# Will this change to a Trainium2 kernel pass its check?

The kernel runs 3 model parts in a row (loftr, wavlm, wan) on the 8 cores of one Trainium2 chip. It is written with Tile and Bass and kept as a source tree under src/, which a build step joins into one file. The check builds it, runs it in the instruction-level simulator with the race detector on, and compares the outputs with a reference. The source before the change passes.

## The change

~~~diff
--- a/src/common/lanes.py
+++ b/src/common/lanes.py
@@ -1,4 +1,5 @@
 from contextlib import contextmanager
+LN_EXP, GELU = "natural_log_exp_and_others", "gelu_apprx_tanh_and_others"
 class Lane:
     def __init__(self, tc, engine, name):
         self.e, self.sem, self.n, self.held = engine, tc.alloc_semaphore(name), 0, []
@@ -30,6 +31,8 @@
         if key not in self._me:
             self._me[key] = engine.partition_id()
         return self._me[key]
+    def table(self, name):
+        self.nc.scalar.preload_act_table_set(name)
     @contextmanager
     def section(self, name, extra=()):
         done = {}
--- a/src/loftr/front.py
+++ b/src/loftr/front.py
@@ -26,9 +26,9 @@
     s.small.up(nc.scalar.dma_start(out=t["l_bv"][0:1, :], in_=ins["loftr_b_v"].unsqueeze(0)), 16)
     s.small.holds(t["l_bias"], t["l_bv"], t["l_vrows"])
     s.rows.holds(t["l_vrows"])
-def later_loads(s, t, ins):
-    for name, src in (("wo", "w_o"), ("wup", "w_mup"), ("wdown", "w_mdown")):
-        s.halves(("l", name), t["l_" + name], ins["loftr_" + src])
+def later_loads(s, t, ins, names):
+    for name in names:
+        s.halves(("l", name), t["l_w" + name.lstrip("m")], ins["loftr_w_" + name])
 def tokens_in(h, s, k, t):
     nc, pe, dve = h.nc, h.pe, h.dve
     bank = h.bank[0]
--- a/src/loftr/layer.py
+++ b/src/loftr/layer.py
@@ -1,4 +1,5 @@
 from src.common import consts, vectors
+from src.common.lanes import GELU, LN_EXP
 from src.loftr import attend, close, front
 def _names(t, *names):
     return [t["l_" + n] for n in names]
@@ -8,6 +9,7 @@
         nc.gpsimd.memset(t["l_qbd"][:, :, :, :], 0.0)
         zeroed = h.pool.up(nc.gpsimd.memset(t["l_v1"][:, :, :], 1.0))
         front.loads(h, s, k, t, ins)
+        h.table(LN_EXP)
         h.dve.wait(*s.at["eye"])
         h.pe.wait(h.dve, consts.first(h, k))
         x = front.tokens_in(h, s, k, t)
@@ -40,6 +42,7 @@
         mixed = attend.mix(h, k, t, pa, pb)
         x1, x1b = close.project(h, k, t, mixed)
         have = close.second_norm(h, k, t, x1b)
+        h.table(GELU)
         y = close.feed_forward(h, k, t, have)
         h.pe.holds(*_names(t, "got", "sm", "v1", "qbd", "pa", "pb", "mix", "mixT", "x1b", "sq", "h", "hid", "wo", "wup", "wdown", "bias"), *h.bank)
         h.pe.holds(*(k[n] for n in ("ident", "ones", "pick80", "masked")))
--- a/src/schedule.py
+++ b/src/schedule.py
@@ -31,10 +31,11 @@
     y1_all = nc.dram_tensor("y1_all", [8, 64, 768], BF16)
     loftr.opening(h, s, k, l, ins)
     with s.block(h, "stream_loftr"):
-        loftr_front.later_loads(s, l, ins)
+        loftr_front.later_loads(s, l, ins, ("o", "mup"))
     wavlm.zeros(h, k, w)
     exchange.gather(tc, l["l_got"][:, :, :], l["l_send"][:, :])
-    with s.block(h, "stream_wavlm", small=s.late):
+    with s.block(h, "stream_wavlm", gate=l["l_got"], small=s.late):
+        loftr_front.later_loads(s, l, ins, ("mdown",))
         wavlm_loads.loads(s, w, ins)
         wavlm_loads.small_loads(h, s.late, nc.sync, k, w, ins)
         wan_loads.vector_rows(h, s.late, nc.sync, k["rows2"], ins)
@@ -47,44 +48,51 @@
     exchange.gather(tc, w["w_vg"][:, :, :], w["w_vs"][:, :])
     loftr.rows_out(h, k, l)
     with s.block(h, "stream_cross", gate=w["w_vg"], small=s.late):
-        wan_loads.late_small(h, s.late, nc.sync, n, ins)
-        wan_loads.cross_columns(s, n, ins)
         wavlm_loads.ffn_loads(s, w, ins)
         wan_loads.mod_columns(s, n, ins, 0)
+        wan_loads.mod_columns(s, n, ins, 1)
+        wan_loads.late_small(h, s.late, nc.sync, n, ins)
     wavlm.attention(h, s, k, w, l["l_y"], l["l_y"][:, :, 0:NA])
     exchange.gather(tc, flat(w["w_xg"]), flat3(w["w_nb"]))
-    wan.cross_sources(h, k, n)
-    with s.block(h, "stream_mod", gate=w["w_xg"]):
-        wan_loads.mod_columns(s, n, ins, 1)
+    wan.modulation(h, k, n)
+    exchange.gather(tc, n["n_modg"][:, :].rearrange("p (r c) -> p r c", r=8), n["n_msend"][:, :])
+    exchange.quiet_gather(tc, y0_all[:, :, :], l["l_ynat"][:, :], "R p f -> S R p f", w["w_xg"][:, :, :, :])
+    with s.block(h, "stream_slots", gate=w["w_xg"]):
         wan_loads.slot_columns(h, s, n, ins)
-    exchange.quiet_gather(tc, y0_all[:, :, :], l["l_ynat"][:, :], "R p f -> S R p f", w["w_xg"][:, :, :, :])
+        wan_loads.cross_columns(s, n, ins)
     wavlm.feed_forward(h, k, w)
     exchange.scatter(tc, flat(w["w_parts"]), flat(w["w_part"]))
-    exchange.gather(tc, n["n_kv2g"][:, :, :, :, :].rearrange("p t a r c -> p (t a) r c"), flat(n["n_kvs2"], "p t a c -> p (t a) c"), "R p j c -> S p j R c")
-    wan.modulation(h, k, n)
+    wan.spread(h, k, n)
+    wan.fold(h, n, range(0, 4))
+    wan.mem_columns(h, k, n)
     with s.block(h, "stream_o", gate=w["w_parts"]):
         wan_loads.square(s, n, ins, "o", range(0, 3))
     wavlm.finish(h, k, w)
     wan.input_norm(h, k, n, w)
-    exchange.gather(tc, n["n_modg"][:, :].rearrange("p (r c) -> p r c", r=8), n["n_msend"][:, :])
     exchange.gather(tc, flat(n["n_ng"]), flat3(n["n_wn"]))
-    wan.columns(h, k, n)
+    wan.fold(h, n, range(4, 6))
+    wan.cross_project(h, k, n)
     with s.block(h, "stream_cq", gate=n["n_ng"], small=s.late):
         wan_loads.rope_rows(h, s.late, nc.sync, n, ins)
         wan_loads.square(s, n, ins, "o", range(3, 4))
-        wan_loads.square(s, n, ins, "cq", range(0, 3))
-    wan.rope_tables(h, k, n)
+        wan_loads.square(s, n, ins, "cq", range(0, 2))
     wan.queries_keys(h, k, n)
     exchange.gather(tc, n["n_sg"][:, :], n["n_srow"][:, :], "R p f -> S (R p) f")
-    wan.cross_keys(h, k, n)
+    exchange.quiet_gather(
+        tc, n["n_kv2g"][:, :, :, :, :].rearrange("p t a r c -> p (t a) r c"), flat(n["n_kvs2"], "p t a c -> p (t a) c"),
+        "R p j c -> S p j R c", n["n_sg"][:, :])
+    wan.rope_tables(h, k, n)
     wan.values_rope(h, k, n)
+    with s.block(h, "stream_co", gate=n["n_sg"]):
+        wan_loads.square(s, n, ins, "cq", range(2, 4))
+        wan_loads.square(s, n, ins, "co", range(0, 2))
     wan.self_attention(h, k, n)
     exchange.scatter(tc, flat(n["n_recv"]), flat(n["n_send"]))
+    wan.cross_keys(h, k, n)
     wan.zeros(h, n)
     wavlm.rows_out(h, k, w)
-    with s.block(h, "stream_co", gate=n["n_recv"]):
-        wan_loads.square(s, n, ins, "cq", range(3, 4))
-        wan_loads.square(s, n, ins, "co", range(0, 4))
+    with s.block(h, "stream_ffn", gate=n["n_recv"]):
+        wan_loads.square(s, n, ins, "co", range(2, 4))
     wan.token_stages(h, k, n, w)
     with s.block(h, "stream_ffn"):
         wan_loads.feed_forward(s, n, ins)
--- a/src/wan/layer.py
+++ b/src/wan/layer.py
@@ -1,4 +1,5 @@
 from src.common import ffn
+from src.common.lanes import GELU, LN_EXP
 from src.wan import close, crosskv, mod, qkv, rope, selfatt, tokens
 from src.wan.config import B_UP, KA, KB, KT, QA, QB, UP_ROWS, UP_TILES
 def _names(t, *ns):
@@ -6,6 +7,7 @@
 def cond(h, k, t):
     with h.section("wan_cond"):
         mod.silu(h, k, t)
+        h.table(LN_EXP)
         h.act.holds(t["n_mods"], k["vecs2"])
         h.dve.holds(*_names(t, "sc", "mods"), k["vecs2"])
 def modulation(h, k, t):
@@ -13,24 +15,33 @@
         mod.columns(h, k, t, h.bank[7])
         h.pe.holds(*_names(t, "wmod", "sc"), h.bank[7])
         h.dve.holds(t["n_msend"], k["vecs2"], h.bank[7])
-def cross_sources(h, k, t):
+def mem_columns(h, k, t):
     with h.section("wan_mem"):
         crosskv.turn_mem(h, k, t, h.bank[0:3])
+        h.pe.holds(*_names(t, "mem", "memT"), k["ident"], *h.bank[0:3])
+        h.act.holds(t["n_memT"], h.bank[1])
+        h.dve.holds(t["n_memT"], h.bank[0], h.bank[2])
+def cross_project(h, k, t):
+    with h.section("wan_cross_project"):
         crosskv.project(h, k, t, h.bank[3:5])
-        h.pe.holds(*_names(t, "mem", "memT", "wckv", "bckv"), k["ident"], k["ones"], *h.bank[0:5])
-        h.act.holds(*_names(t, "memT", "kvs2"), *h.bank[0:5])
-        h.dve.holds(*_names(t, "memT", "kvs2"), *h.bank[0:5])
+        h.pe.holds(*_names(t, "memT", "wckv", "bckv"), k["ones"], *h.bank[3:5])
+        h.act.holds(t["n_kvs2"], h.bank[4])
+        h.dve.holds(t["n_kvs2"], h.bank[3])
 def cross_keys(h, k, t):
     with h.section("wan_keys"):
         crosskv.keys(h, k, t, h.bank[0:3])
         h.pe.holds(t["n_kv2g"], k["ident"], *h.bank[0:3])
         h.act.holds(*_names(t, "kv2g", "junk", "r2", "gg", "k2T"), *h.bank[0:3])
         h.dve.holds(*_names(t, "kv2g", "gg", "r2", "k2T"), k["vecs2"], *h.bank[0:3])
-def columns(h, k, t):
+def spread(h, k, t):
+    with h.section("wan_spread"):
+        mod.slot_bias(h, k, t, h.bank[5], mod.spread(h, t))
+        h.pe.holds(*_names(t, "raw", "mod0"), h.bank[5])
+        h.dve.holds(*_names(t, "mod0", "modg", "mods", "bslot"), k["vecs2"], h.bank[5])
+def fold(h, t, rows):
     with h.section("wan_fold"):
-        mod.fold(h, k, t, h.bank[3], mod.spread(h, t))
-        h.pe.holds(*_names(t, "raw", "mod0"), h.bank[3])
-        h.dve.holds(*_names(t, "raw", "mod0", "modg", "mods", "wf", "junk32", "bslot"), k["vecs2"], h.bank[3])
+        mod.fold(h, t, rows)
+        h.dve.holds(*_names(t, "raw", "mods", "wf", "junk32"))
 def rope_tables(h, k, t):
     with h.section("wan_tables"):
         rope.tables(h, k, t, h.bank[4:6])
@@ -75,6 +86,7 @@
         tokens.cross(h, k, t, q)
         x3b = tokens.cross_output(h, k, t)
         tokens.second_norm(h, k, t, x3b)
+        h.table(GELU)
         h.pe.holds(*_names(t, "recv", "mixB", "wo", "bias", "x2b", "wcq", "sq", "q2p", "k2T", "p2", "pT2", "kv2g", "cmix", "wco", "x3b"))
         h.pe.holds(k["pick64"], k["ones"], k["ident"], *h.bank)
         h.act.holds(*_names(t, "x2", "x2b", "sq", "rs", "p2", "neg", "tot", "pT2", "cmix", "x3", "x3b", "c"), *h.bank)
--- a/src/wan/mod.py
+++ b/src/wan/mod.py
@@ -26,7 +26,7 @@
     for at in (SCALE1, SCALE2):
         ins = nc.vector.tensor_scalar(m[:, at : at + 12], g[:, at : at + 12], 1.0, None, ALU.add)
     return dve.up(ins)
-def fold(h, k, t, bank, ready):
+def slot_bias(h, k, t, bank, ready):
     nc, pe, dve = h.nc, h.pe, h.dve
     pe.wait(dve, ready)
     for slot in range(6):
@@ -35,17 +35,16 @@
                 bank[:, slot : slot + 1], lhsT=t["n_raw"][:, kk, slot, :], rhs=t["n_mod0"][:, kk : kk + 1],
                 start=kk == 0, stop=kk == 11,
             )
-    done = pe.up(ins)
-    dve.wait(dve, ready)
+    dve.wait(pe, pe.up(ins))
+    return dve.up(nc.vector.tensor_tensor(t["n_bslot"][:, 0:6], bank[:, 0:6], k["vecs2"][:, B_SLOT : B_SLOT + 6], ALU.add))
+def fold(h, t, rows):
+    nc, dve = h.nc, h.dve
     tmp = t["n_junk32"]
-    for kk in range(6):
+    for kk in rows:
         top, low = (t["n_raw"][:, i, :, :].rearrange("p s c -> p (s c)") for i in (kk, 6 + kk))
         dve.then(nc.vector.tensor_scalar(tmp[:, :], low, t["n_mods"][:, SCALE1 + 6 + kk : SCALE1 + 7 + kk], None, ALU.mult))
-        ins = nc.vector.scalar_tensor_tensor(
+        dve.then(nc.vector.scalar_tensor_tensor(
             t["n_wf"][:, kk, :, :].rearrange("p s c -> p (s c)"), top, t["n_mods"][:, SCALE1 + kk : SCALE1 + kk + 1], tmp[:, :],
             ALU.mult, ALU.add,
-        )
-        dve.then(ins)
-    dve.wait(pe, done)
-    return dve.up(nc.vector.tensor_tensor(t["n_bslot"][:, 0:6], bank[:, 0:6], k["vecs2"][:, B_SLOT : B_SLOT + 6], ALU.add))
+        ))
 
--- a/src/wavlm/layer.py
+++ b/src/wavlm/layer.py
@@ -1,4 +1,5 @@
 from src.common import ffn, vectors
+from src.common.lanes import GELU, LN_EXP
 from src.wan.config import ROWS_USED
 from src.wavlm import attend, close, qkv
 from src.wavlm.config import B_UP, FF_TILES, KT
@@ -25,6 +26,7 @@
         used = [*h.bank[0:5], *h.bank[6:8]]
         attend.window_attention(h, s, k, t)
         close.project(h, k, t, view)
+        h.table(GELU)
         h.pe.holds(*_names(t, "kg", "qbd", "pos", "p", "vn", "pT", "mixT", "wo", "bias", "x1b", "sq"), *used)
         h.pe.holds(*(k[n] for n in ("ident", "flip", "pick64", "ones")))
         h.act.holds(*_names(t, "p", "pT", "neg", "sum", "mixT", "x1", "x1b", "c", "sq", "rs", "n", "nb"), *used)
@@ -33,6 +35,7 @@
     with h.section("wavlm_ffn"):
         bias = k["vecs2"][:, B_UP : B_UP + FF_TILES]
         have = ffn.up(h, x=t["w_xg"], w=t["w_wup"], bias=bias, hid=t["w_hid"], kt=KT, tiles=FF_TILES, rows=128, banks=h.bank[0:2])
+        h.table(LN_EXP)
         ffn.down(h, hid=t["w_hid"], w=t["w_wdown"], send=t["w_part"], tiles=FF_TILES, rows=128, nt=KT, banks=h.bank[2:8], have=have)
         h.pe.holds(*_names(t, "xg", "wup", "wdown", "hid"), *h.bank)
         h.act.holds(*_names(t, "hid", "part"), k["vecs2"], *h.bank)
~~~

## Review

The diff reorders collectives, stream blocks and compute sections in src/schedule.py, so that file is the place to start. Question: what is the order before the change up to line 80, and which functions and tiles does each line of the schedule name?

~~~text
$ cat -n src/schedule.py | sed -n '1,80p'
1	from src.common import consts, exchange
2	from src.common.arena import Arena, BF16
3	from src.common.lanes import Hands, Lane
4	from src.common.stream import Stream
5	from src.loftr import front as loftr_front
6	from src.loftr import layer as loftr
7	from src.loftr import plan as loftr_plan
8	from src.loftr.config import NA, NB
9	from src.wan import layer as wan
10	from src.wan import loads as wan_loads
11	from src.wan import plan as wan_plan
12	from src.wavlm import layer as wavlm
13	from src.wavlm import plan as wavlm_plan
14	from src.wavlm import qkv as wavlm_loads
15	def flat(t, pattern="p a b c -> p a (b c)"):
16	    return t[:, :, :, :].rearrange(pattern)
17	def flat3(t):
18	    return t[:, :, :].rearrange("p a b -> p (a b)")
19	def run(tc, ins, outs):
20	    nc = tc.nc
21	    arena = Arena(nc)
22	    h = Hands(tc)
23	    s = Stream(tc)
24	    s.small, s.rows, s.late, s.v = (Lane(tc, None, n) for n in ("small", "rows", "late", "v"))
25	    k = arena.plan(consts.ROWS)
26	    l, w, n = arena.plan(loftr_plan.ROWS), arena.plan(wavlm_plan.ROWS), arena.plan(wan_plan.ROWS)
27	    ins = {name: v[:] for name, v in ins.items()}
28	    ins["table"] = nc.inline_tensor(consts.table_data(), name="table_in")[:, :]
29	    ins["percore"] = nc.inline_tensor(consts.per_core_data().reshape(8 * 128, consts.PER_CORE), name="percore_in")[:, :]
30	    y0_all = nc.dram_tensor("y0_all", [8, 80, 768], BF16)
31	    y1_all = nc.dram_tensor("y1_all", [8, 64, 768], BF16)
32	    loftr.opening(h, s, k, l, ins)
33	    with s.block(h, "stream_loftr"):
34	        loftr_front.later_loads(s, l, ins)
35	    wavlm.zeros(h, k, w)
36	    exchange.gather(tc, l["l_got"][:, :, :], l["l_send"][:, :])
37	    with s.block(h, "stream_wavlm", small=s.late):
38	        wavlm_loads.loads(s, w, ins)
39	        wavlm_loads.small_loads(h, s.late, nc.sync, k, w, ins)
40	        wan_loads.vector_rows(h, s.late, nc.sync, k["rows2"], ins)
41	    loftr.inside(h, k, l)
42	    loftr.closing(h, k, l)
43	    wavlm.vector_table(h, k, w)
44	    wan.cond(h, k, n)
45	    wavlm.project(h, s, k, w, l["l_y"], l["l_y"][:, :, 0:NA])
46	    exchange.gather(tc, flat(w["w_kg"]), flat3(w["w_ks"]))
47	    exchange.gather(tc, w["w_vg"][:, :, :], w["w_vs"][:, :])
48	    loftr.rows_out(h, k, l)
49	    with s.block(h, "stream_cross", gate=w["w_vg"], small=s.late):
50	        wan_loads.late_small(h, s.late, nc.sync, n, ins)
51	        wan_loads.cross_columns(s, n, ins)
52	        wavlm_loads.ffn_loads(s, w, ins)
53	        wan_loads.mod_columns(s, n, ins, 0)
54	    wavlm.attention(h, s, k, w, l["l_y"], l["l_y"][:, :, 0:NA])
55	    exchange.gather(tc, flat(w["w_xg"]), flat3(w["w_nb"]))
56	    wan.cross_sources(h, k, n)
57	    with s.block(h, "stream_mod", gate=w["w_xg"]):
58	        wan_loads.mod_columns(s, n, ins, 1)
59	        wan_loads.slot_columns(h, s, n, ins)
60	    exchange.quiet_gather(tc, y0_all[:, :, :], l["l_ynat"][:, :], "R p f -> S R p f", w["w_xg"][:, :, :, :])
61	    wavlm.feed_forward(h, k, w)
62	    exchange.scatter(tc, flat(w["w_parts"]), flat(w["w_part"]))
63	    exchange.gather(tc, n["n_kv2g"][:, :, :, :, :].rearrange("p t a r c -> p (t a) r c"), flat(n["n_kvs2"], "p t a c -> p (t a) c"), "R p j c -> S p j R c")
64	    wan.modulation(h, k, n)
65	    with s.block(h, "stream_o", gate=w["w_parts"]):
66	        wan_loads.square(s, n, ins, "o", range(0, 3))
67	    wavlm.finish(h, k, w)
68	    wan.input_norm(h, k, n, w)
69	    exchange.gather(tc, n["n_modg"][:, :].rearrange("p (r c) -> p r c", r=8), n["n_msend"][:, :])
70	    exchange.gather(tc, flat(n["n_ng"]), flat3(n["n_wn"]))
71	    wan.columns(h, k, n)
72	    with s.block(h, "stream_cq", gate=n["n_ng"], small=s.late):
73	        wan_loads.rope_rows(h, s.late, nc.sync, n, ins)
74	        wan_loads.square(s, n, ins, "o", range(3, 4))
75	        wan_loads.square(s, n, ins, "cq", range(0, 3))
76	    wan.rope_tables(h, k, n)
77	    wan.queries_keys(h, k, n)
78	    exchange.gather(tc, n["n_sg"][:, :], n["n_srow"][:, :], "R p f -> S (R p) f")
79	    wan.cross_keys(h, k, n)
80	    wan.values_rope(h, k, n)
~~~

The schedule lines 32-80 printed the old order up to there: stream blocks, some with a gate tile, and collectives in between. Lines 25-26 plan one arena by consts.ROWS, loftr_plan.ROWS, wavlm_plan.ROWS and wan_plan.ROWS. The change moves some loads earlier and some later, so placement matters. Question: what byte ranges does src/wan/plan.py give the n_ tiles moved by the diff?

~~~text
$ cat -n src/wan/plan.py | sed -n '1,80p'
1	from src.common.arena import BF16, F32
2	ROWS = [
3	    ("n_wmod", [128, 12, 1152], BF16, "W1", 36864),
4	    ("n_wo", [128, 12, 1536], BF16, "W1", 0),
5	    ("n_wcq", [128, 12, 1536], BF16, "W1", 36864),
6	    ("n_wco", [128, 12, 1536], BF16, "W2", 0),
7	    ("n_wup", [128, 12, 560], BF16, "W1", 0),
8	    ("n_wdown", [112, 5, 1536], BF16, "W1", 13440),
9	    ("n_hg", [128, 8, 12, 64], BF16, "W1", 36864),
10	    ("n_part", [128, 8, 12, 64], BF16, "W1", 49152),
11	    ("n_parts", [128, 8, 12, 64], BF16, "W1", 61440),
12	    ("n_raw", [128, 12, 6, 128], BF16, "WM", 0),
13	    ("n_wckv", [128, 12, 384], BF16, "WM", 18432),
14	    ("n_wf", [128, 6, 6, 128], BF16, "WF", 0),
15	    ("n_mem", [128, 2, 1536], BF16, "W1", 18432),
16	    ("n_memT", [128, 12, 256], BF16, "W1", 24576),
17	    ("n_junk", [128, 1536], BF16, "W2", 27648),
18	    ("n_junk32", [128, 768], F32, "W2", 30720),
19	    ("n_kvs2", [128, 2, 2, 192], BF16, "W1", 64512),
20	    ("n_kv2g", [128, 2, 2, 8, 192], BF16, "AC", 0),
21	    ("n_k2T", [128, 12, 256], BF16, "AC", 12288),
22	    ("n_modg", [128, 72], F32, "CK", 15456),
23	    ("n_mods", [128, 72], F32, "CK", 15744),
24	    ("n_sc", [128, 12], BF16, "CK", 16032),
25	    ("n_mod0", [128, 12], BF16, "CK", 16064),
26	    ("n_bslot", [128, 8], F32, "CK", 16096),
27	    ("n_msend", [128, 9], F32, "CK", 16160),
28	    ("n_gg", [128, 12], F32, "CK", 16224),
29	    ("n_r2", [128, 2], F32, "CK", 16288),
30	    ("n_bias", [12, 4, 128], BF16, "CK", 7264),
31	    ("n_bckv", [1, 384], BF16, "CK", 8544),
32	    ("n_wn", [128, 6, 64], BF16, "AC", 29888),
33	    ("n_ng", [128, 8, 6, 64], BF16, "W2", 18432),
34	    ("n_csn", [128, 12, 64], BF16, "AC", 35264),
35	    ("n_dup", [128, 12, 128], BF16, "W2", 24576),
36	    ("n_cs", [128, 2, 768], BF16, "WM", 24576),
37	    ("n_kq", [128, 1792], BF16, "WM", 0),
38	    ("n_rot", [128, 1792], BF16, "WM", 3584),
39	    ("n_sqr", [128, 2, 512], BF16, "WM", 7168),
40	    ("n_t1", [128, 512], BF16, "WM", 9216),
41	    ("n_t2", [128, 512], BF16, "WM", 10240),
42	    ("n_rk", [128, 512], F32, "WM", 11264),
43	    ("n_p", [128, 3, 512], BF16, "WM", 13312),
44	    ("n_v", [128, 4, 256], BF16, "WM", 16384),
45	    ("n_pT", [128, 4, 768], BF16, "WM", 18432),
46	    ("n_srow", [1, 1024], BF16, "AC", 25280),
47	    ("n_sg", [8, 1024], BF16, "AC", 31424),
48	    ("n_neg", [128, 6], F32, "AC", 23296),
49	    ("n_tot", [128, 6], F32, "AC", 23328),
50	    ("n_rq", [128, 6], F32, "AC", 23360),
51	    ("n_send", [128, 8, 2, 64], BF16, "AC", 18432),
52	    ("n_recv", [128, 8, 2, 64], BF16, "AC", 20480),
53	    ("n_mixB", [128, 4, 64], BF16, "AC", 22784),
54	    ("n_x2", [128, 12, 64], F32, "W2", 36864),
55	    ("n_x2b", [128, 12, 64], BF16, "W2", 39936),
56	    ("n_x3", [128, 12, 64], F32, "W2", 41472),
57	    ("n_x3b", [128, 12, 64], BF16, "W2", 44544),
58	    ("n_q2p", [128, 6, 4, 64], BF16, "WM", 0),
59	    ("n_p2", [128, 6, 256], BF16, "WM", 3072),
60	    ("n_pT2", [128, 12, 128], BF16, "WM", 6144),
61	    ("n_cmix", [128, 12, 64], BF16, "WM", 9216),
62	    ("n_c", [128, 12, 64], F32, "WM", 10752),
63	    ("n_sq", [128, 12, 64], BF16, "WM", 13824),
64	    ("n_n", [128, 12, 64], BF16, "WM", 15360),
65	    ("n_h3", [128, 12, 64], BF16, "WM", 16896),
66	    ("n_rs", [128, 64], F32, "AC", 22528),
67	    ("n_hid", [112, 5, 512], BF16, "WM", 18432),
68	    ("n_y", [128, 12, 64], BF16, "WM", 0),
69	    ("n_ynat", [128, 768], BF16, "WM", 3072),
70	    ("n_yall", [128, 8, 768], BF16, "AC", 0),
71	]
~~~

The schedule lines 33-75 showed each loading block opened through s.block of the Stream class imported from src/common/stream.py, some with gate and small arguments. Question: what do the gate and small arguments wait for, on which queue, and what do halves and the block hold?

~~~text
$ cat -n src/common/stream.py | sed -n '1,70p'
1	from contextlib import contextmanager
2	from src.common.lanes import Lane
3	RING = 12
4	class Stream:
5	    def __init__(self, tc):
6	        self.tc = tc
7	        self.ring = [Lane(tc, tc.nc.sync, f"ring{i}") for i in range(RING)]
8	        self.turn = 0
9	        self.at = {}
10	    @contextmanager
11	    def block(self, h, name, gate=None, small=None):
12	        with h.section(name, [*self.ring, *([small] if small else [])]):
13	            if gate is not None:
14	                sp = self.tc.nc.sync
15	                h.sp.up(sp.keepalive_nop([sp.lower_ap(gate[:])]))
16	                h.sp.holds(gate)
17	            yield
18	    def load(self, dst, src, holds, engine=None):
19	        lane = self.ring[self.turn % RING]
20	        self.turn += 1
21	        engine = engine or self.tc.nc.sync
22	        if lane.n:
23	            engine.wait_ge(lane.sem, lane.n)
24	        lane.up(engine.dma_start(out=dst, in_=src), 16)
25	        lane.holds(holds, at=lane.n)
26	        return lane, lane.n
27	    def halves(self, key, dst, w, parts=2):
28	        src = weight_view(w)
29	        kt = src.shape[1]
30	        for i in range(parts):
31	            rows = slice(i * kt // parts, (i + 1) * kt // parts)
32	            self.at[(*key, i)] = self.load(dst[:, rows, :], src[:, rows, :], dst)
33	def weight_view(w):
34	    return w.rearrange("(k p) n -> p k n", p=128)
~~~

The plan puts n_wo at W1 0 with 36864 bytes, n_mem at W1 18432 and n_memT at W1 24576, while stream.py lines 12-16 wait through a nop that claims the gate tile. In the diff, square "o" range(0, 3) stands between mem_columns and cross_project. Question: which slices do square, cross_columns, slot_columns and mod_columns load, and which tiles does each hold?

~~~text
$ cat -n src/wan/loads.py | sed -n '1,60p'
1	from concourse import bass
2	from src.common.stream import weight_view
3	from src.wan.config import B_MOD, B_SLOT, B_UP, COND, G_CK, G_CQ, G_SLOT
4	def slots(me):
5	    return (me // 2) * 3 + (me % 2) * 2, (me // 2) * 3 + 1
6	def vector_rows(h, lane, engine, rows, ins):
7	    def up(dst, src):
8	        lane.up(engine.dma_start(out=dst, in_=src), 16)
9	    def lines(name):
10	        return ins["wan_" + name].rearrange("(n p) -> n p", p=128)
11	    up(rows[COND : COND + 12, :], ins["wan_cond"].rearrange("o (n p) -> (o n) p", p=128))
12	    up(rows[B_MOD : B_MOD + 9, :], lines("b_mod"))
13	    heads = slots(h.me(engine))
14	    for i, name in enumerate(("b_q", "b_k", "b_v")):
15	        for j in range(2):
16	            up(rows[B_SLOT + 2 * i + j : B_SLOT + 2 * i + j + 1, :], lines(name)[bass.ds(heads[j], 1), :])
17	    for i, name in enumerate(("g_qn", "g_kn")):
18	        for j in range(2):
19	            up(rows[G_SLOT + 2 * i + j : G_SLOT + 2 * i + j + 1, :], lines(name)[bass.ds(heads[j], 1), :])
20	    up(rows[G_CQ : G_CQ + 12, :], lines("g_cqn"))
21	    up(rows[G_CK : G_CK + 12, :], lines("g_ckn"))
22	    up(rows[B_UP : B_UP + 5, 0:112], ins["wan_b_up"].rearrange("(n p) -> n p", p=112))
23	def cross_columns(s, t, ins):
24	    s.halves(("n", "mem"), t["n_mem"], ins["wan_mem"], parts=1)
25	    for i, name in enumerate(("w_ck", "w_cv")):
26	        s.load(t["n_wckv"][:, :, i * 192 : i * 192 + 192], weight_view(ins["wan_" + name]), t["n_wckv"])
27	def mod_columns(s, t, ins, part):
28	    src = weight_view(ins["wan_w_mod"])
29	    rows = slice(6 * part, 6 * part + 6)
30	    s.load(t["n_wmod"][:, rows, :], src[:, rows, :], t["n_wmod"])
31	def slot_columns(h, s, t, ins):
32	    heads = slots(h.me(h.nc.sync))
33	    for i, name in enumerate(("w_q", "w_k", "w_v")):
34	        for j in range(2):
35	            src = weight_view(ins["wan_" + name])[:, :, bass.ds(heads[j] * 128, 128)]
36	            s.load(t["n_raw"][:, :, 2 * i + j, :], src, t["n_raw"])
37	def square(s, t, ins, name, parts):
38	    src = weight_view(ins["wan_w_" + name])
39	    for i in parts:
40	        rows = slice(3 * i, 3 * i + 3)
41	        s.load(t["n_w" + name][:, rows, :], src[:, rows, :], t["n_w" + name])
42	def feed_forward(s, t, ins):
43	    s.load(t["n_wup"][:, :, :], weight_view(ins["wan_w_up"]), t["n_wup"])
44	    s.load(t["n_wdown"][:, :, :], ins["wan_w_down"].rearrange("(k p) n -> p k n", p=112), t["n_wdown"])
45	def late_small(h, lane, engine, t, ins):
46	    for i, name in enumerate(("b_o", "b_cq", "b_co", "b_down")):
47	        lane.up(engine.dma_start(out=t["n_bias"][:, i, :], in_=ins["wan_" + name].rearrange("(n p) -> n p", p=128)), 16)
48	    for i, name in enumerate(("b_ck", "b_cv")):
49	        lane.up(engine.dma_start(out=t["n_bckv"][0:1, i * 192 : i * 192 + 192], in_=ins["wan_" + name].unsqueeze(0)), 16)
50	    lane.holds(t["n_bias"], t["n_bckv"])
51	def rope_rows(h, lane, engine, t, ins):
52	    half = h.me(engine) % 2
53	    for i, name in enumerate(("cos", "sin")):
54	        src = ins["wan_" + name].rearrange("(a p) d -> p a d", p=128)
55	        lane.up(engine.dma_start(out=t["n_csn"][:, i * 6 : i * 6 + 4, :], in_=src), 16)
56	        lane.up(engine.dma_start(out=t["n_csn"][:, i * 6 + 4 : i * 6 + 6, :], in_=src[:, bass.ds(half * 2, 2), :]), 16)
57	    lane.holds(t["n_csn"])
~~~

The plan lines 4 and 16 printed n_memT inside the span of n_wo in W1, and the diff splits cross_sources into mem_columns and cross_project around that load. Question: which engines read and write n_mem, n_memT, n_wckv and n_kvs2 in crosskv, and what do they wait for?

~~~text
$ cat -n src/wan/crosskv.py | sed -n '1,60p'
1	import math
2	from concourse import mybir
3	from src.common import norms
4	from src.wan.config import D, EPS, G_CK, G_CQ
5	ALU, ACT = mybir.AluOpType, mybir.ActivationFunctionType
6	BF16 = mybir.dt.bfloat16
7	def turn_mem(h, k, t, banks):
8	    nc, pe, act, dve = h.nc, h.pe, h.act, h.dve
9	    for b, bank in enumerate(banks):
10	        view = bank[:, :].bitcast(BF16)
11	        for i in range(4):
12	            for tt in range(2):
13	                at = i * 256 + tt * 128
14	                src = t["n_mem"][:, tt, (b * 4 + i) * 128 : (b * 4 + i) * 128 + 128]
15	                ins = nc.tensor.transpose(view[:, at : at + 128], src, k["ident"][:, :])
16	        turned = pe.up(ins)
17	        lane, copy = (act, nc.scalar.copy) if b % 2 else (dve, nc.vector.tensor_copy)
18	        lane.wait(pe, turned)
19	        have = lane.up(copy(t["n_memT"][:, b * 4 : b * 4 + 4, :], view.rearrange("p (k r) -> p k r", r=256)))
20	        pe.wait(lane, have)
21	def project(h, k, t, banks):
22	    nc, pe, act, dve = h.nc, h.pe, h.act, h.dve
23	    for tt, bank in enumerate(banks):
24	        out = bank[:, 0:384]
25	        nc.tensor.matmul(out, lhsT=k["ones"][0:1, :], rhs=t["n_bckv"][0:1, :], start=True, stop=False)
26	        for kk in range(12):
27	            ins = nc.tensor.matmul(out, lhsT=t["n_memT"][:, kk, tt * 128 : tt * 128 + 128], rhs=t["n_wckv"][:, kk, :], start=False, stop=kk == 11)
28	        done = pe.up(ins)
29	        lane, copy = (act, nc.scalar.copy) if tt else (dve, nc.vector.tensor_copy)
30	        lane.wait(pe, done)
31	        lane.up(copy(t["n_kvs2"][:, tt, :, :], out.rearrange("p (a c) -> p a c", a=2)))
32	def keys(h, k, t, banks):
33	    nc, pe, act, dve = h.nc, h.pe, h.act, h.dve
34	    vecs = k["vecs2"]
35	    dve.up(nc.vector.tensor_tensor(t["n_gg"][:, :], vecs[:, G_CQ : G_CQ + 12], vecs[:, G_CK : G_CK + 12], ALU.mult))
36	    gains = dve.n
37	    for tt in range(2):
38	        src = t["n_kv2g"][:, tt, 0, :, :].rearrange("p r c -> p (r c)")
39	        act.then(nc.scalar.activation(t["n_junk"][:, :], src, ACT.Square, accum_out=t["n_r2"][:, tt : tt + 1]))
40	    scale = norms.rsqrt(h, t["n_r2"][:, :], t["n_r2"][:, :], 1.0 / D, EPS)
41	    dve.wait(act, scale)
42	    for tt in range(2):
43	        src = t["n_kv2g"][:, tt, 0, :, :].rearrange("p r c -> p (r c)")
44	        ins = nc.vector.tensor_scalar(src, src, t["n_r2"][:, tt : tt + 1], None, ALU.mult)
45	    pe.wait(dve, dve.up(ins))
46	    act.wait(dve, gains)
47	    free = {}
48	    for b in range(3):
49	        bank = banks[b]
50	        view = bank[:, :].bitcast(BF16)
51	        for i in range(4):
52	            head = b * 4 + i
53	            for tt in range(2):
54	                src = t["n_kv2g"][:, tt, 0, :, :].rearrange("p r c -> p (r c)")[:, head * 128 : head * 128 + 128]
55	                ins = nc.tensor.transpose(view[:, i * 256 + tt * 128 : i * 256 + tt * 128 + 128], src, k["ident"][:, :])
56	        turned = pe.up(ins)
57	        lane = act if b % 2 else dve
58	        lane.wait(pe, turned)
59	        for i in range(4):
60	            head = b * 4 + i
~~~

The schedule lines 21-26 place four plans through the Arena class from src/common/arena.py, and the offsets in the regions W1, W2, WM, WF, AC and CK are printed without a base. Question: what are the region bases, and how does the arena treat tiles that overlap?

~~~text
$ grep -rnE . src/common/arena.py
1:from concourse import mybir
2:BF16, F32 = mybir.dt.bfloat16, mybir.dt.float32
3:SIZES = dict(W1=73728, W2=46080, WM=27648, WF=9216, CK=16384, AC=38912)
4:def region_starts():
5:    at, out = 0, {}
6:    for name, size in SIZES.items():
7:        out[name] = at
8:        at += size
9:    return out, at
10:STARTS, TOTAL = region_starts()
11:class Arena:
12:    def __init__(self, nc):
13:        self.nc = nc
14:        self.base = -(-nc.sbuf_base // 32) * 32
15:        self.fence = nc.alloc_sbuf_tensor("arena", [128, TOTAL], mybir.dt.uint8, align_bytes=32)
16:        self.placed = {}
17:    def place(self, name, shape, dtype, region, offset=0):
18:        size = mybir.dt.size(dtype)
19:        for n in shape[1:]:
20:            size *= n
21:        assert offset % 32 == 0 and offset + size <= SIZES[region], (name, offset, size, region)
22:        t = self.nc.alloc_sbuf_tensor_at(name, list(shape), dtype, offset=self.base + STARTS[region] + offset)
23:        self.placed[name] = t
24:        return t
25:    def plan(self, rows):
26:        return {name: self.place(name, shape, dtype, region, offset) for name, shape, dtype, region, offset in rows}
~~~

The stream.py lines 12-16 call h.section, h.sp.up and holds, which come from the Lane and Hands classes of src/common/lanes.py, a file that the diff also edits. Question: how do section, holds, up, wait and then order an access against other tiles?

~~~text
$ cat -n src/common/lanes.py | sed -n '1,75p'
1	from contextlib import contextmanager
2	class Lane:
3	    def __init__(self, tc, engine, name):
4	        self.e, self.sem, self.n, self.held = engine, tc.alloc_semaphore(name), 0, []
5	    def up(self, ins, by=1):
6	        ins.then_inc(self.sem, by)
7	        self.n += by
8	        return self.n
9	    def then(self, ins):
10	        self.wait(self, self.up(ins))
11	        return self.n
12	    def wait(self, lane, count):
13	        if count:
14	            self.e.wait_ge(lane.sem, count)
15	    def holds(self, *tensors, at=None):
16	        self.held.append((at, [t[:] for t in tensors]))
17	class Hands:
18	    def __init__(self, tc):
19	        self.tc, self.nc = tc, tc.nc
20	        nc = tc.nc
21	        self.pe, self.act, self.dve, self.pool = (
22	            Lane(tc, e, n) for e, n in ((nc.tensor, "pe"), (nc.scalar, "act"), (nc.vector, "dve"), (nc.gpsimd, "pool"))
23	        )
24	        self.sp = Lane(tc, nc.sync, "sp")
25	        self.lanes = [self.pe, self.act, self.dve, self.pool, self.sp]
26	        self._me = {}
27	        self.bank = [nc.alloc_psum_tensor(f"bank{i}", [128, 512]) for i in range(8)]
28	    def me(self, engine):
29	        key = str(engine.engine)
30	        if key not in self._me:
31	            self._me[key] = engine.partition_id()
32	        return self._me[key]
33	    @contextmanager
34	    def section(self, name, extra=()):
35	        done = {}
36	        lanes = [*self.lanes, *extra]
37	        for lane in lanes:
38	            lane.n, lane.held = 0, []
39	        with self.tc.tile_critical(name=name, done=done):
40	            yield
41	            for lane in lanes:
42	                assert lane.n or not lane.held, f"{name}: {lane.sem} holds tensors but never counts"
43	                if lane.n:
44	                    done[(lane.sem, lane.n)] = []
45	                for at, tensors in lane.held:
46	                    done.setdefault((lane.sem, at or lane.n), []).extend(tensors)
~~~

Arena lines 22-24 place tiles at fixed offsets, and square rows 0-8 of n_wo span W1 0 to 9*3072=27648, over n_memT from 24576, six 512-byte columns; turn_mem line 19 writes it and project line 27 reads it. Question: which library lines track overlapping tensors or stale reads, and define tile_critical and preload_act_table_set?

~~~text
$ grep -rnE 'def (tile_critical|preload_act_table_set|alloc_sbuf_tensor_at|lower_ap|keepalive_nop)|[Oo]verlap.*(tensor|region|byte|addr)|(stale|uninit|unwritten|[Ss]hadow|poison).*(read|tensor|memory)|another tensor' lib/concourse
(library or docs, not printed)
~~~

The loads.py lines 23-36 showed that mod_columns part 1, cross_columns and slot_columns fill n_wmod, n_mem, n_wckv and n_raw, and the diff moves the first two of these loads across wavlm.attention. Question: which w_ tiles, following the wavlm_plan import on schedule line 13, lie in the same bytes of W1, WM, WF, W2, CK and AC?

~~~text
$ cat -n src/wavlm/plan.py | sed -n '1,60p'
1	from src.common.arena import BF16, F32
2	ROWS = [
3	    ("w_wk", [128, 6, 768], BF16, "W2", 0),
4	    ("w_wv", [128, 6, 768], BF16, "W2", 9216),
5	    ("w_wq", [128, 6, 768], BF16, "W2", 18432),
6	    ("w_wo", [128, 6, 768], BF16, "W2", 27648),
7	    ("w_wup", [128, 6, 384], BF16, "W2", 36864),
8	    ("w_wdown", [128, 3, 768], BF16, "W2", 41472),
9	    ("w_bias", [6, 5, 128], BF16, "CK", 10336),
10	    ("w_bv", [1, 768], BF16, "CK", 11616),
11	    ("w_mixT", [128, 6, 64], BF16, "CK", 13152),
12	    ("w_vs", [64, 768], BF16, "CK", 13920),
13	    ("w_pos", [128, 6, 256], BF16, "WF", 0),
14	    ("w_qbd", [128, 6, 2, 64], BF16, "WF", 3072),
15	    ("w_vn", [128, 2, 768], BF16, "WF", 4608),
16	    ("w_vg", [64, 8, 768], BF16, "AC", 0),
17	    ("w_kg", [128, 8, 6, 64], BF16, "AC", 12288),
18	    ("w_ks", [128, 6, 64], BF16, "AC", 18432),
19	    ("w_neg", [128, 6], F32, "AC", 19200),
20	    ("w_sum", [128, 6], F32, "AC", 19232),
21	    ("w_x1", [128, 6, 64], F32, "AC", 19456),
22	    ("w_x1b", [128, 6, 64], BF16, "AC", 20992),
23	    ("w_rs", [128, 64], F32, "AC", 21760),
24	    ("w_sq", [128, 6, 64], BF16, "AC", 22016),
25	    ("w_p", [128, 6, 256], BF16, "AC", 25280),
26	    ("w_pT", [128, 12, 128], BF16, "AC", 28352),
27	    ("w_c", [128, 6, 64], F32, "AC", 31424),
28	    ("w_n", [128, 6, 64], F32, "AC", 32960),
29	    ("w_nb", [128, 6, 64], BF16, "AC", 34496),
30	    ("w_hid", [128, 3, 512], BF16, "AC", 35264),
31	    ("w_xg", [128, 8, 6, 64], BF16, "W2", 0),
32	    ("w_part", [128, 8, 6, 64], BF16, "W2", 6144),
33	    ("w_parts", [128, 8, 6, 64], BF16, "W2", 12288),
34	    ("w_x2", [128, 6, 64], F32, "AC", 25280),
35	    ("w_x2b", [128, 6, 64], BF16, "AC", 26816),
36	    ("w_y", [128, 6, 64], BF16, "AC", 27584),
37	    ("w_ynat", [64, 768], BF16, "AC", 28352),
38	]
~~~

The library grep pointed to lib/concourse/bass_interp_rust.pyi lines 444-465, where reads of unwritten bytes or bytes of another tensor raise by default, and the wavlm plan printed no tile in W1 or WM. Question: what exactly does that check compare for a placed tensor like n_memT after a write through n_wo?

~~~text
$ cat -n lib/concourse/bass_interp_rust.pyi | sed -n '440,510p'
(library or docs, not printed)
~~~

The wavlm plan lines 3-37 showed W2 tiles, of which w_wo (27648 to 36864) covers n_junk32 at W2 30720, and the library grep pointed to lib/concourse/tile_rust.pyi line 849 for tile_critical. Question: how does tile_critical order a section against earlier ones whose tensors overlap, and does its name have to be unique?

~~~text
$ cat -n lib/concourse/tile_rust.pyi | sed -n '845,915p'
(library or docs, not printed)
~~~

The stub line 852 showed name as an optional string, without a uniqueness rule or an ordering rule; by bass_interp_rust.pyi lines 461-463 the check is on by default and then raises at a read of unwritten bytes or of another tensor's. The diff also turns one gather into quiet_gather. Question: what do gather, quiet_gather and scatter in exchange (schedule line 1) wait on and signal?

~~~text
$ cat -n src/common/exchange.py | sed -n '1,60p'
1	ALL = [list(range(8))]
2	def _send(tc, dst, src, **how):
3	    with tc.collective(replica_groups=ALL, shared_outs=[dst], sems=1) as cc:
4	        (got,) = cc.sems
5	        inc = cc.remote_dma_broadcast_einops(dst, src, remote_sem=got, **how)
6	        cc.wait_inc(got, inc, acquire=[dst])
7	def quiet_gather(tc, dst, src, pattern, after):
8	    pool = tc.nc.gpsimd
9	    gate = pool.keepalive_nop([pool.lower_ap(after)])
10	    with tc.issue_after(gate.ins):
11	        gather(tc, dst, src, pattern)
12	def gather(tc, dst, src, pattern="R p f -> S p R f"):
13	    _send(tc, dst, src, repeat=pattern)
14	def scatter(tc, dst, src, pattern="R p S f -> S p R f"):
15	    _send(tc, dst, src, rearrange=pattern)
~~~

The exchange lines 2-15 showed that each transfer opens a collective of its own with sems=1, whose semaphore is named in a wait_inc with acquire=[dst], and quiet_gather issues after a pool nop on its gate tile; these lines did not show whether the new gates can block. The n_memT overlap with n_wo stays the heaviest hazard. Question: does the check stop at the read of n_memT in project, crosskv.py line 27?

## Verdict

1. The change splits cross_sources: mem_columns (turn_mem) stays before block stream_o, while cross_project (project) moves after it.
2. In src/wan/plan.py line 16 places n_memT at W1 24576, 12 columns of 256*2=512 bytes. Line 4 places n_wo at W1 0, 12 rows of 1536*2=3072 bytes. The diff has no hunk for this file.
3. In src/wan/loads.py lines 37-41 load "o" range(0, 3) as rows 0-8, bytes 0 to 9*3072=27648. That covers (27648-24576)/512=6 columns of n_memT, kk 0-5.
4. Before, schedule line 56 ran both parts ahead of lines 65-66, so the matmul at crosskv.py line 27 read n_memT first.
5. Now the order is write n_memT (line 19), load n_wo over it, read n_memT. Tile likely orders these by address, so a wait protects the order but not the bytes.
6. By the stub bass_interp_rust.pyi lines 461-463 the check is on by default, and then a read that meets unwritten bytes or another tensor's raises. The matmul at kk 0 finds those of n_wo: a bad read, ahead of any comparison of values.
7. n_kvs2 at W1 64512 meets n_wcq row 9 (36864+9*3072=64512), but "cq" range(0, 2) ends at 36864+6*3072=55296. The later "cq" range(2, 4) reaches it after the gather is issued; its ordering is open.
8. Open, weighed lighter: loftr placement and s.at keys, gates and quiet_gather blocking, table sets, the repeated name stream_ffn, and n_junk32 in W2 against w_wo.

Forecast: bad read.

## The check

~~~text
tile_stack_loftr_wavlm_wan.py: 36 modules, 1764 lines
E   concourse.bass_interp.WorkerFailure: Worker process crashed during simulation: 1 (exit code 1), 2 (exit code 1), 3 (exit code 1), 4 (exit code 1), 5 (exit code 1), 6 (exit code 1), 7 (exit code 1), 8 (exit code 1)
E   Worker 1 raised RuntimeError: Attempt to read data for sbuf tensor timed_kernel/n_memT_191 (id: 104) accessed memory that's potentially conflicting with
E     - timed_kernel/n_wo_179 (debug: Some(OpDebugInfo(OpDebugInfoData { op_name: None, tensorizer_id: None, filename: Some("tile_stack_loftr_wavlm_wan.py"), lineno: Some(25), bass_funcname: Some("common_arena__Arena.place"), kernel_name: Some("test_tile_stack_loftr_wavlm_wan:timed_kernel"), 
E    [len(self.mem_ids) = 158]
E   caused by RuntimeError: in instruction I-1707: OpDebugInfo(OpDebugInfoData { op_name: None, tensorizer_id: None, filename: Some("tile_stack_loftr_wavlm_wan.py"), lineno: Some(890), bass_funcname: Some("wan_crosskv__project"), kernel_name: Some("test_tile_stack_loftr_wavlm_wan:timed_kernel"), 
E   (The other workers' errors are in this exception's `raised`, and on stderr.)
1 failed
~~~

## Finding the cause

The check stopped at the read in wan_crosskv__project of n_memT over bytes of n_wo, as asked. A place at W1 66048, behind n_kvs2 (64512+1536), would hold 6144 bytes up to 72192, below 73728. Question: which l_ tiles of loftr_plan, imported on schedule line 7, lie in W1 from 66048 on?

~~~text
$ cat -n src/loftr/plan.py | sed -n '1,60p'
1	from src.common.arena import BF16, F32
2	ROWS = [
3	    ("l_wk", [128, 6, 768], BF16, "W1", 0),
4	    ("l_wv", [128, 6, 768], BF16, "W1", 9216),
5	    ("l_wq", [128, 6, 768], BF16, "W1", 18432),
6	    ("l_wo", [128, 6, 768], BF16, "W1", 27648),
7	    ("l_wup", [128, 6, 1536], BF16, "W1", 36864),
8	    ("l_wdown", [128, 12, 768], BF16, "W1", 55296),
9	    ("l_bias", [12, 5, 128], BF16, "CK", 7264),
10	    ("l_bv", [1, 768], BF16, "CK", 8544),
11	    ("l_vrows", [128, 128], BF16, "CK", 10080),
12	    ("l_xrow", [80, 768], BF16, "AC", 1856),
13	    ("l_xT", [128, 6, 80], BF16, "AC", 3392),
14	    ("l_c", [128, 6, 80], F32, "AC", 4352),
15	    ("l_sq", [128, 6, 80], BF16, "AC", 6272),
16	    ("l_rs", [128, 80], F32, "AC", 7232),
17	    ("l_n", [128, 6, 80], BF16, "AC", 7552),
18	    ("l_h", [128, 6, 80], BF16, "AC", 8512),
19	    ("l_kT", [128, 6, 80], BF16, "AC", 9472),
20	    ("l_e1", [128, 480], F32, "AC", 10432),
21	    ("l_e2", [128, 480], F32, "AC", 12352),
22	    ("l_qbd", [128, 6, 2, 80], BF16, "AC", 14272),
23	    ("l_v1", [80, 12, 65], BF16, "AC", 16192),
24	    ("l_knat", [80, 768], BF16, "AC", 17760),
25	    ("l_send", [128, 780], BF16, "AC", 19296),
26	    ("l_got", [128, 8, 780], BF16, "AC", 20864),
27	    ("l_sm", [80, 12, 80], BF16, "AC", 33344),
28	    ("l_pa", [128, 390], BF16, "AC", 35264),
29	    ("l_pb", [128, 390], BF16, "AC", 36064),
30	    ("l_x1", [128, 6, 80], F32, "AC", 36864),
31	    ("l_mix", [80, 768], BF16, "AC", 10432),
32	    ("l_mixT", [128, 6, 80], BF16, "AC", 12352),
33	    ("l_x1b", [128, 6, 80], BF16, "AC", 17760),
34	    ("l_hid", [128, 12, 80], BF16, "AC", 20864),
35	    ("l_y", [128, 6, 80], BF16, "AC", 22784),
36	    ("l_ynat", [80, 768], BF16, "AC", 23744),
37	]
~~~

The message named n_memT and n_wo together with the project function, and a new place for n_memT must be free from its write to its last read. Question: which lines over src name W1 tiles n_memT, memT, n_parts, n_wcq, kvs2 or memory regions by the string W1?

~~~text
$ grep -rnE 'memT|"W1"|kvs2|n_parts|"wcq"|n_wcq' src
src/wan/tokens.py:34:    done = matmul.square(h, banks=banks, w=t["n_wcq"], x=t["n_x2b"], bias=t["n_bias"][:, 1, :], pick=k["pick64"])
src/wan/layer.py:21:        h.pe.holds(*_names(t, "mem", "memT"), k["ident"], *h.bank[0:3])
src/wan/layer.py:22:        h.act.holds(t["n_memT"], h.bank[1])
src/wan/layer.py:23:        h.dve.holds(t["n_memT"], h.bank[0], h.bank[2])
src/wan/layer.py:27:        h.pe.holds(*_names(t, "memT", "wckv", "bckv"), k["ones"], *h.bank[3:5])
src/wan/layer.py:28:        h.act.holds(t["n_kvs2"], h.bank[4])
src/wan/layer.py:29:        h.dve.holds(t["n_kvs2"], h.bank[3])
src/wan/layer.py:90:        h.pe.holds(*_names(t, "recv", "mixB", "wo", "bias", "x2b", "wcq", "sq", "q2p", "k2T", "p2", "pT2", "kv2g", "cmix", "wco", "x3b"))
src/wan/close.py:14:    done = ffn.fold(h, k, parts=t["n_parts"], bias=t["n_bias"][:, 3, :], banks=h.bank[0:2], nt=KT)
src/wan/crosskv.py:19:        have = lane.up(copy(t["n_memT"][:, b * 4 : b * 4 + 4, :], view.rearrange("p (k r) -> p k r", r=256)))
src/wan/crosskv.py:27:            ins = nc.tensor.matmul(out, lhsT=t["n_memT"][:, kk, tt * 128 : tt * 128 + 128], rhs=t["n_wckv"][:, kk, :], start=False, stop=kk == 11)
src/wan/crosskv.py:31:        lane.up(copy(t["n_kvs2"][:, tt, :, :], out.rearrange("p (a c) -> p a c", a=2)))
src/wan/plan.py:3:    ("n_wmod", [128, 12, 1152], BF16, "W1", 36864),
src/wan/plan.py:4:    ("n_wo", [128, 12, 1536], BF16, "W1", 0),
src/wan/plan.py:5:    ("n_wcq", [128, 12, 1536], BF16, "W1", 36864),
src/wan/plan.py:7:    ("n_wup", [128, 12, 560], BF16, "W1", 0),
src/wan/plan.py:8:    ("n_wdown", [112, 5, 1536], BF16, "W1", 13440),
src/wan/plan.py:9:    ("n_hg", [128, 8, 12, 64], BF16, "W1", 36864),
src/wan/plan.py:10:    ("n_part", [128, 8, 12, 64], BF16, "W1", 49152),
src/wan/plan.py:11:    ("n_parts", [128, 8, 12, 64], BF16, "W1", 61440),
src/wan/plan.py:15:    ("n_mem", [128, 2, 1536], BF16, "W1", 18432),
src/wan/plan.py:16:    ("n_memT", [128, 12, 256], BF16, "W1", 24576),
src/wan/plan.py:19:    ("n_kvs2", [128, 2, 2, 192], BF16, "W1", 64512),
src/schedule.py:82:        tc, n["n_kv2g"][:, :, :, :, :].rearrange("p t a r c -> p (t a) r c"), flat(n["n_kvs2"], "p t a c -> p (t a) c"),
src/schedule.py:102:    exchange.scatter(tc, flat(n["n_parts"]), flat(n["n_part"]))
src/loftr/plan.py:3:    ("l_wk", [128, 6, 768], BF16, "W1", 0),
src/loftr/plan.py:4:    ("l_wv", [128, 6, 768], BF16, "W1", 9216),
src/loftr/plan.py:5:    ("l_wq", [128, 6, 768], BF16, "W1", 18432),
src/loftr/plan.py:6:    ("l_wo", [128, 6, 768], BF16, "W1", 27648),
src/loftr/plan.py:7:    ("l_wup", [128, 6, 1536], BF16, "W1", 36864),
src/loftr/plan.py:8:    ("l_wdown", [128, 12, 768], BF16, "W1", 55296),
~~~

The message from worker 1 named one read in project, and it says that the other workers' errors are in the exception's `raised` and on stderr. The schedule now holds the change. Question: in what order do mem_columns, the stream blocks and cross_project stand there, and which blocks load n_wo and n_wcq before the read?

~~~text
$ cat -n src/schedule.py | sed -n '48,106p'
48	    exchange.gather(tc, w["w_vg"][:, :, :], w["w_vs"][:, :])
49	    loftr.rows_out(h, k, l)
50	    with s.block(h, "stream_cross", gate=w["w_vg"], small=s.late):
51	        wavlm_loads.ffn_loads(s, w, ins)
52	        wan_loads.mod_columns(s, n, ins, 0)
53	        wan_loads.mod_columns(s, n, ins, 1)
54	        wan_loads.late_small(h, s.late, nc.sync, n, ins)
55	    wavlm.attention(h, s, k, w, l["l_y"], l["l_y"][:, :, 0:NA])
56	    exchange.gather(tc, flat(w["w_xg"]), flat3(w["w_nb"]))
57	    wan.modulation(h, k, n)
58	    exchange.gather(tc, n["n_modg"][:, :].rearrange("p (r c) -> p r c", r=8), n["n_msend"][:, :])
59	    exchange.quiet_gather(tc, y0_all[:, :, :], l["l_ynat"][:, :], "R p f -> S R p f", w["w_xg"][:, :, :, :])
60	    with s.block(h, "stream_slots", gate=w["w_xg"]):
61	        wan_loads.slot_columns(h, s, n, ins)
62	        wan_loads.cross_columns(s, n, ins)
63	    wavlm.feed_forward(h, k, w)
64	    exchange.scatter(tc, flat(w["w_parts"]), flat(w["w_part"]))
65	    wan.spread(h, k, n)
66	    wan.fold(h, n, range(0, 4))
67	    wan.mem_columns(h, k, n)
68	    with s.block(h, "stream_o", gate=w["w_parts"]):
69	        wan_loads.square(s, n, ins, "o", range(0, 3))
70	    wavlm.finish(h, k, w)
71	    wan.input_norm(h, k, n, w)
72	    exchange.gather(tc, flat(n["n_ng"]), flat3(n["n_wn"]))
73	    wan.fold(h, n, range(4, 6))
74	    wan.cross_project(h, k, n)
75	    with s.block(h, "stream_cq", gate=n["n_ng"], small=s.late):
76	        wan_loads.rope_rows(h, s.late, nc.sync, n, ins)
77	        wan_loads.square(s, n, ins, "o", range(3, 4))
78	        wan_loads.square(s, n, ins, "cq", range(0, 2))
79	    wan.queries_keys(h, k, n)
80	    exchange.gather(tc, n["n_sg"][:, :], n["n_srow"][:, :], "R p f -> S (R p) f")
81	    exchange.quiet_gather(
82	        tc, n["n_kv2g"][:, :, :, :, :].rearrange("p t a r c -> p (t a) r c"), flat(n["n_kvs2"], "p t a c -> p (t a) c"),
83	        "R p j c -> S p j R c", n["n_sg"][:, :])
84	    wan.rope_tables(h, k, n)
85	    wan.values_rope(h, k, n)
86	    with s.block(h, "stream_co", gate=n["n_sg"]):
87	        wan_loads.square(s, n, ins, "cq", range(2, 4))
88	        wan_loads.square(s, n, ins, "co", range(0, 2))
89	    wan.self_attention(h, k, n)
90	    exchange.scatter(tc, flat(n["n_recv"]), flat(n["n_send"]))
91	    wan.cross_keys(h, k, n)
92	    wan.zeros(h, n)
93	    wavlm.rows_out(h, k, w)
94	    with s.block(h, "stream_ffn", gate=n["n_recv"]):
95	        wan_loads.square(s, n, ins, "co", range(2, 4))
96	    wan.token_stages(h, k, n, w)
97	    with s.block(h, "stream_ffn"):
98	        wan_loads.feed_forward(s, n, ins)
99	    exchange.gather(tc, flat(n["n_hg"]), flat3(n["n_h3"]))
100	    exchange.quiet_gather(tc, y1_all[:, :, :], w["w_ynat"][:, :], "R p f -> S R p f", n["n_hg"][:, :, :, :])
101	    wan.feed_forward(h, k, n)
102	    exchange.scatter(tc, flat(n["n_parts"]), flat(n["n_part"]))
103	    y0 = outs[0]
104	    nc.scalar.dma_start(out=y0[0:512, :].rearrange("(r p) f -> r p f", p=NA), in_=y0_all[:, 0:NA, :])
105	    nc.scalar.dma_start(out=y0[512:640, :].rearrange("(r p) f -> r p f", p=NB), in_=y0_all[:, NA:, :])
106	    nc.scalar.dma_start(out=outs[1][:, :].rearrange("(r p) f -> r p f", p=NA), in_=y1_all[:, :, :])
~~~

The grep over src listed the W1 tiles: at 66048-72192 lie l_wdown (55296 to 73728), n_wcq and n_parts. Schedule lines 67-78 put cross_project ahead of cq rows 0-5, and line 87 loads rows 6-11 later. Question: do the sections moved around queries_keys, rope_tables and cross_keys keep what each reads?

~~~text
$ cat -n src/wan/layer.py | sed -n '18,96p'
18	def mem_columns(h, k, t):
19	    with h.section("wan_mem"):
20	        crosskv.turn_mem(h, k, t, h.bank[0:3])
21	        h.pe.holds(*_names(t, "mem", "memT"), k["ident"], *h.bank[0:3])
22	        h.act.holds(t["n_memT"], h.bank[1])
23	        h.dve.holds(t["n_memT"], h.bank[0], h.bank[2])
24	def cross_project(h, k, t):
25	    with h.section("wan_cross_project"):
26	        crosskv.project(h, k, t, h.bank[3:5])
27	        h.pe.holds(*_names(t, "memT", "wckv", "bckv"), k["ones"], *h.bank[3:5])
28	        h.act.holds(t["n_kvs2"], h.bank[4])
29	        h.dve.holds(t["n_kvs2"], h.bank[3])
30	def cross_keys(h, k, t):
31	    with h.section("wan_keys"):
32	        crosskv.keys(h, k, t, h.bank[0:3])
33	        h.pe.holds(t["n_kv2g"], k["ident"], *h.bank[0:3])
34	        h.act.holds(*_names(t, "kv2g", "junk", "r2", "gg", "k2T"), *h.bank[0:3])
35	        h.dve.holds(*_names(t, "kv2g", "gg", "r2", "k2T"), k["vecs2"], *h.bank[0:3])
36	def spread(h, k, t):
37	    with h.section("wan_spread"):
38	        mod.slot_bias(h, k, t, h.bank[5], mod.spread(h, t))
39	        h.pe.holds(*_names(t, "raw", "mod0"), h.bank[5])
40	        h.dve.holds(*_names(t, "mod0", "modg", "mods", "bslot"), k["vecs2"], h.bank[5])
41	def fold(h, t, rows):
42	    with h.section("wan_fold"):
43	        mod.fold(h, t, rows)
44	        h.dve.holds(*_names(t, "raw", "mods", "wf", "junk32"))
45	def rope_tables(h, k, t):
46	    with h.section("wan_tables"):
47	        rope.tables(h, k, t, h.bank[4:6])
48	        h.pe.holds(t["n_dup"], k["ident"], *h.bank[4:6])
49	        h.act.holds(t["n_cs"], h.bank[5])
50	        h.dve.holds(*_names(t, "csn", "dup", "cs"), h.bank[4])
51	def input_norm(h, k, t, w):
52	    with h.section("wan_input"):
53	        close.input_norm(h, k, t, w, lambda: None)
54	        h.pe.holds(w["w_y"], w["w_sq"], k["ones"], *h.bank[6:8])
55	        h.act.holds(w["w_c"], w["w_sq"], w["w_rs"], h.bank[7])
56	        h.dve.holds(w["w_y"], w["w_c"], w["w_rs"], t["n_wn"], *h.bank[6:8])
57	def queries_keys(h, k, t):
58	    with h.section("wan_qk"):
59	        qkv.project(h, k, t)
60	        h.pe.holds(*_names(t, "ng", "wf", "sqr"), k["cols"], *h.bank[0:6])
61	        h.act.holds(*_names(t, "sqr", "bslot"), *h.bank[0:6])
62	        h.dve.holds(*_names(t, "kq", "bslot"), k["vecs2"], *h.bank[0:6])
63	def values_rope(h, k, t):
64	    with h.section("wan_rope"):
65	        qkv.values(h, t)
66	        for i, slot in enumerate((KA, KB, QA, QB)):
67	            rope.rotate(h, k, t, at=qkv.AT[slot], n=qkv.WIDTH[slot], bank=h.bank[i], have=0, table=512 if slot == QB else 0)
68	        h.pe.holds(*_names(t, "ng", "wf", "kq"), k["swap"], *h.bank[0:4], *h.bank[6:8])
69	        h.act.holds(t["n_v"], *h.bank[6:8])
70	        h.dve.holds(*_names(t, "v", "kq", "cs", "t1", "t2", "rot"), *h.bank[0:4], *h.bank[6:8])
71	def self_attention(h, k, t):
72	    with h.section("wan_selfatt"):
73	        keys, rq = selfatt.scales(h, k, t)
74	        selfatt.attention(h, k, t, keys, rq)
75	        h.pe.holds(*_names(t, "sg", "rot", "p", "v", "pT"), k["ones"], k["ident"], *h.bank)
76	        h.act.holds(*_names(t, "rk", "rq", "p", "neg", "tot", "pT", "send", "bslot"), *h.bank)
77	        h.dve.holds(*_names(t, "rk", "rq", "rot", "p", "neg", "tot", "pT", "send", "bslot"), k["percore"], *h.bank)
78	def zeros(h, t):
79	    with h.section("wan_zeros"):
80	        h.pool.up(h.nc.gpsimd.memset(t["n_q2p"][:, :, 1:3, :], 0.0))
81	        h.pool.holds(t["n_q2p"])
82	def token_stages(h, k, t, w):
83	    with h.section("wan_tokens"):
84	        x2b = tokens.output(h, k, t, w["w_y"][:, :, :])
85	        q = tokens.queries(h, k, t, x2b)
86	        tokens.cross(h, k, t, q)
87	        x3b = tokens.cross_output(h, k, t)
88	        tokens.second_norm(h, k, t, x3b)
89	        h.table(GELU)
90	        h.pe.holds(*_names(t, "recv", "mixB", "wo", "bias", "x2b", "wcq", "sq", "q2p", "k2T", "p2", "pT2", "kv2g", "cmix", "wco", "x3b"))
91	        h.pe.holds(k["pick64"], k["ones"], k["ident"], *h.bank)
92	        h.act.holds(*_names(t, "x2", "x2b", "sq", "rs", "p2", "neg", "tot", "pT2", "cmix", "x3", "x3b", "c"), *h.bank)
93	        h.dve.holds(*_names(t, "recv", "mixB", "x2", "mods", "q2p", "rs", "neg", "tot", "p2", "pT2", "cmix", "x3", "c", "n", "h3"), w["w_y"], *h.bank)
94	def feed_forward(h, k, t):
95	    with h.section("wan_ffn"):
96	        bias = k["vecs2"][:, B_UP : B_UP + 5]
~~~

The diff shows that l_wdown is loaded through later_loads in block stream_wavlm, far ahead of mem_columns, and its reader has not been printed. Question: which lines over src read or hold l_wdown, by the name wdown?

~~~text
$ grep -rnE wdown src
src/wan/layer.py:98:        ffn.down(h, hid=t["n_hid"], w=t["n_wdown"], send=t["n_part"], tiles=UP_TILES, rows=UP_ROWS, nt=KT, banks=h.bank[2:8], have=have)
src/wan/layer.py:99:        h.pe.holds(*_names(t, "hg", "wup", "wdown", "hid"), *h.bank)
src/wan/plan.py:8:    ("n_wdown", [112, 5, 1536], BF16, "W1", 13440),
src/wan/loads.py:44:    s.load(t["n_wdown"][:, :, :], ins["wan_w_down"].rearrange("(k p) n -> p k n", p=112), t["n_wdown"])
src/wavlm/layer.py:39:        ffn.down(h, hid=t["w_hid"], w=t["w_wdown"], send=t["w_part"], tiles=FF_TILES, rows=128, nt=KT, banks=h.bank[2:8], have=have)
src/wavlm/layer.py:40:        h.pe.holds(*_names(t, "xg", "wup", "wdown", "hid"), *h.bank)
src/wavlm/plan.py:8:    ("w_wdown", [128, 3, 768], BF16, "W2", 41472),
src/loftr/layer.py:47:        h.pe.holds(*_names(t, "got", "sm", "v1", "qbd", "pa", "pb", "mix", "mixT", "x1b", "sq", "h", "hid", "wo", "wup", "wdown", "bias"), *h.bank)
src/loftr/close.py:34:    done = pe.up(matmul.weight_cols(nc, h.bank[0], t["l_wdown"], t["l_hid"], 12, 6, N))
src/loftr/plan.py:8:    ("l_wdown", [128, 12, 768], BF16, "W1", 55296),
~~~

The layer lines 45-62 showed that rope_tables holds banks 4 and 5 and queries_keys banks 0-5, schedule lines 79-84 put queries_keys first, and the grep gave close.py line 34 as a reader of l_wdown ahead of mem_columns. Question: does qkv.project leave anything in banks 4 or 5 that a later section reads?

~~~text
$ cat -n src/wan/qkv.py | sed -n '1,75p'
1	from concourse import bass, mybir
2	from src.wan.config import G_SLOT, KA, KB, QA, QB, VA
3	ALU, ACT = mybir.AluOpType, mybir.ActivationFunctionType
4	AT = {KA: 0, KB: 512, QA: 1024, QB: 1536}
5	WIDTH = {KA: 512, KB: 512, QA: 512, QB: 256}
6	def project(h, k, t):
7	    nc, pe, act, dve = h.nc, h.pe, h.act, h.dve
8	    ng, wf = t["n_ng"], t["n_wf"]
9	    half = h.me(nc.tensor) % 2
10	    cols = k["cols"]
11	    squares, have, sums = {}, {}, []
12	    rows = {KA: h.bank[4], KB: h.bank[4], QA: h.bank[5], QB: h.bank[5]}
13	    def add_squares(slot):
14	        sq = t["n_sqr"][:, order.index(slot) % 2, 0 : WIDTH[slot]]
15	        pe.wait(act, squares[slot])
16	        out = rows[slot]
17	        if slot == QB:
18	            for i in range(2):
19	                ins = nc.tensor.matmul(
20	                    out[0:1, i * 256 : i * 256 + 256], lhsT=cols[:, 2 + i : 3 + i], rhs=sq, start=False, stop=True, skip_group_check=True)
21	        else:
22	            which = 1 if slot == KB else 0
23	            ins = nc.tensor.matmul(
24	                out[0:1, :], lhsT=cols[:, which : which + 1], rhs=sq, start=slot != KB, stop=slot == KB, skip_group_check=True)
25	        sums.append(pe.up(ins))
26	    order = [KA, KB, QA, QB]
27	    for i, slot in enumerate(order):
28	        n = WIDTH[slot]
29	        out = h.bank[i][:, 0:n]
30	        for kk in range(6):
31	            rhs = ng[:, bass.ds(half * 4, 4), kk, :] if slot == QB else ng[:, :, kk, :]
32	            ins = nc.tensor.matmul(out, lhsT=wf[:, kk, slot, :], rhs=rhs, start=kk == 0, stop=kk == 5)
33	        done = pe.up(ins)
34	        if i:
35	            add_squares(order[i - 1])
36	        act.wait(pe, done)
37	        if i >= 2:
38	            act.wait(pe, sums[i - 2])
39	        squares[slot] = act.up(nc.scalar.activation(t["n_sqr"][:, i % 2, 0:n], out, ACT.Square, bias=t["n_bslot"][:, slot : slot + 1]))
40	        dve.wait(act, squares[slot])
41	        have[slot] = dve.up(nc.vector.tensor_scalar(
42	            t["n_kq"][:, AT[slot] : AT[slot] + n], out, t["n_bslot"][:, slot : slot + 1],
43	            k["vecs2"][:, G_SLOT + slot : G_SLOT + slot + 1], ALU.add, ALU.mult))
44	    add_squares(QB)
45	    act.wait(pe, sums[1])
46	    act.up(nc.scalar.copy(t["n_srow"][0:1, 0:512], h.bank[4][0:1, :]))
47	    act.holds(t["n_srow"], at=act.n)
48	    dve.wait(pe, sums[3])
49	    dve.up(nc.vector.tensor_copy(t["n_srow"][0:1, 512:1024], h.bank[5][0:1, :]))
50	    dve.holds(t["n_srow"], at=dve.n)
51	    return have
52	def values(h, t):
53	    nc, pe, act, dve = h.nc, h.pe, h.act, h.dve
54	    for b in range(2):
55	        bank = h.bank[6 + b]
56	        for r in range(4 * b, 4 * b + 4):
57	            out = bank[(r % 2) * 64 : (r % 2) * 64 + 64, ((r // 2) % 2) * 256 : ((r // 2) % 2) * 256 + 256]
58	            for kk in range(6):
59	                ins = nc.tensor.matmul(
60	                    out, lhsT=t["n_ng"][:, r, kk, :], rhs=t["n_wf"][:, kk, VA : VA + 2, :], start=kk == 0, stop=kk == 5,
61	                    skip_group_check=True,
62	                )
63	        done = pe.up(ins)
64	        lane, copy = (act, nc.scalar.copy) if b else (dve, nc.vector.tensor_copy)
65	        lane.wait(pe, done)
66	        lane.up(copy(t["n_v"][:, 2 * b : 2 * b + 2, :], bank[:, :].rearrange("p (a c) -> p a c", a=2)))
~~~

The sections queries_keys and rope_tables share PSUM banks 4 and 5, and the message printed so far names n_memT for worker 1. Question: does check.log name any other tensor, instruction or race beside the read of n_memT in project?

~~~text
$ grep -rnE 'conflicting with|Attempt to read|RaceCondition|SemaphoreRace|deadlock|uninitialized|lineno: Some\([0-9]+\), bass_funcname: Some\("wan' check.log
17:RuntimeError: in instruction I-1707: OpDebugInfo(OpDebugInfoData { op_name: None, tensorizer_id: None, filename: Some("tile_stack_loftr_wavlm_wan.py"), lineno: Some(890), bass_funcname: Some("wan_crosskv__project"), kernel_name: Some("test_tile_stack_loftr_wavlm_wan:timed_kernel"),
33:RuntimeError: Attempt to read data for sbuf tensor timed_kernel/n_memT_191 (id: 104) accessed memory that's potentially conflicting with
37:RuntimeError: in instruction I-1707: OpDebugInfo(OpDebugInfoData { op_name: None, tensorizer_id: None, filename: Some("tile_stack_loftr_wavlm_wan.py"), lineno: Some(890), bass_funcname: Some("wan_crosskv__project"), kernel_name: Some("test_tile_stack_loftr_wavlm_wan:timed_kernel"),
53:RuntimeError: Attempt to read data for sbuf tensor timed_kernel/n_memT_191 (id: 104) accessed memory that's potentially conflicting with
57:RuntimeError: in instruction I-1707: OpDebugInfo(OpDebugInfoData { op_name: None, tensorizer_id: None, filename: Some("tile_stack_loftr_wavlm_wan.py"), lineno: Some(890), bass_funcname: Some("wan_crosskv__project"), kernel_name: Some("test_tile_stack_loftr_wavlm_wan:timed_kernel"),
73:RuntimeError: Attempt to read data for sbuf tensor timed_kernel/n_memT_191 (id: 104) accessed memory that's potentially conflicting with
77:RuntimeError: in instruction I-1707: OpDebugInfo(OpDebugInfoData { op_name: None, tensorizer_id: None, filename: Some("tile_stack_loftr_wavlm_wan.py"), lineno: Some(890), bass_funcname: Some("wan_crosskv__project"), kernel_name: Some("test_tile_stack_loftr_wavlm_wan:timed_kernel"),
93:RuntimeError: Attempt to read data for sbuf tensor timed_kernel/n_memT_191 (id: 104) accessed memory that's potentially conflicting with
97:RuntimeError: in instruction I-1707: OpDebugInfo(OpDebugInfoData { op_name: None, tensorizer_id: None, filename: Some("tile_stack_loftr_wavlm_wan.py"), lineno: Some(890), bass_funcname: Some("wan_crosskv__project"), kernel_name: Some("test_tile_stack_loftr_wavlm_wan:timed_kernel"),
113:RuntimeError: Attempt to read data for sbuf tensor timed_kernel/n_memT_191 (id: 104) accessed memory that's potentially conflicting with
117:RuntimeError: in instruction I-1707: OpDebugInfo(OpDebugInfoData { op_name: None, tensorizer_id: None, filename: Some("tile_stack_loftr_wavlm_wan.py"), lineno: Some(890), bass_funcname: Some("wan_crosskv__project"), kernel_name: Some("test_tile_stack_loftr_wavlm_wan:timed_kernel")
133:RuntimeError: Attempt to read data for sbuf tensor timed_kernel/n_memT_191 (id: 104) accessed memory that's potentially conflicting with
[cut]
~~~

The check.log lines printed by that pattern name n_memT_191 in wan_crosskv__project and no race, and qkv lines 46-49 copy the sums in banks 4 and 5 to n_srow within the section. Question: does the check pass with n_memT at W1 66048, clear of n_wo, n_wmod and n_kvs2?

The message names a read of n_memT in wan_crosskv__project over bytes written through n_wo. turn_mem (crosskv.py line 19) fills n_memT in mem_columns, schedule line 67. Lines 68-69 then load n_wo rows 0-8, bytes 0 to 9*3072=27648 of W1, over n_memT at 24576, and cross_project at line 74 reads it (crosskv.py line 27). The change set this off by splitting cross_sources around block stream_o without an edit to plan.py line 16. Bytes 66048 (64512+1536, the end of n_kvs2) to 72192 (66048+6144) are clear at that time: l_wdown was read in close.py line 34, the loftr feed-forward; n_wcq rows 6-11 load at schedule line 87; n_parts receives at line 102.

~~~diff
--- a/src/wan/plan.py
+++ b/src/wan/plan.py
@@ -13,7 +13,7 @@
     ("n_wckv", [128, 12, 384], BF16, "WM", 18432),
     ("n_wf", [128, 6, 6, 128], BF16, "WF", 0),
     ("n_mem", [128, 2, 1536], BF16, "W1", 18432),
-    ("n_memT", [128, 12, 256], BF16, "W1", 24576),
+    ("n_memT", [128, 12, 256], BF16, "W1", 66048),
     ("n_junk", [128, 1536], BF16, "W2", 27648),
     ("n_junk32", [128, 768], F32, "W2", 30720),
     ("n_kvs2", [128, 2, 2, 192], BF16, "W1", 64512),
~~~

The read of n_memT in project should find its own bytes, and the kernel likely passes the check. The order of the schedule is kept as the change set it. What runs after cross_project has not been seen to run, so a later failure there remains possible.

~~~text
tile_stack_loftr_wavlm_wan.py: 36 modules, 1764 lines
Relative error of output 0 in the simulator: 3.018e-03
Relative error of output 1 in the simulator: 8.437e-03
Relative error of output 2 in the simulator: 8.072e-03
1 passed
~~~

## Why

The change split cross_sources in src/schedule.py: mem_columns, which writes n_memT, stayed ahead of block stream_o, and cross_project, which reads it, moved behind that block. In src/wan/plan.py, n_memT at W1 24576 shared bytes with n_wo at W1 0, whose rows 0-8, loaded in stream_o, end at 9*3072=27648. The failed run named n_memT, n_wo and the read in wan_crosskv__project. Moving n_memT alone to W1 66048, with the changed order kept, gave a passing run, which bears out the overlap as the cause.

In these runs the read of n_memT failed where block stream_o, loading n_wo into bytes of n_memT, stood between its write and that read, and it held where stream_o stood after the read or n_memT lay clear of n_wo.

Read before the verdict: src/schedule.py:1-80, src/wan/plan.py:1-80, src/common/stream.py:1-70, src/wan/loads.py:1-60, src/wan/crosskv.py:1-60, src/common/lanes.py:1-75, src/wavlm/plan.py:1-60, lib/concourse/bass_interp_rust.pyi:440-510, lib/concourse/tile_rust.pyi:845-915, src/common/exchange.py:1-60.
